# Will this change to a Trainium2 kernel pass its check?

The kernel runs 3 model parts in a row (internlm, longf, tinymoe) on the 8 cores of one Trainium2 chip. It is written with Tile and Bass and kept as a source tree under src/, which a build step joins into one file. The check builds it, runs it in the instruction-level simulator with the race detector on, and compares the outputs with a reference. The source before the change passes.

## The change

~~~diff
--- a/src/internlm/output.py
+++ b/src/internlm/output.py
@@ -1,5 +1,7 @@
 from src.common.matmul import accumulate
+from src.common.routes import IDS, rank
 from src.internlm.config import BLOCKS, CHUNKS, FIRST, MIX0_IN, MIX1_IN, STEPS, UNITS, block
+LAST = (6, 7)
 def blocks(k, n):
     lo, hi, bank = STEPS[n]
     return k.bank[bank][:, 0 : 128 * (hi - lo)].rearrange("p (b t) -> p b t", t=128)
@@ -22,11 +24,21 @@
     if n == 0:
         pe.wait_ge(s.x1r1, MIX1_IN)
 def block_pe(k, n, b, first=0, end=CHUNKS):
-    t, hi = k.t, STEPS[n][1]
+    t = k.t
     pairs = ((block(t.wo[:, c], b), t.mixT[:, c // 2, c % 2]) for c in range(first, end))
     last = accumulate(k.nc.tensor, one(k, n, b), pairs, new=False, done=end == CHUNKS)
-    if end == CHUNKS and (n == 0 or n == 1 and b == hi - 1):
-        last.then_inc(k.s.ob if n == 0 else k.s.oo, 1)
+    if n == 0:
+        last.then_inc(k.s.ob, 1)
+    return last
+def early_pe(k):
+    for arm in k.nc.tensor.switch_core_id(n=IDS):
+        for b in (3, 4) if rank(arm) not in LAST else ():
+            block_pe(k, 1, b)
+def late_pe(k):
+    for arm in k.nc.tensor.switch_core_id(n=IDS):
+        for b, lo in ((6, 12), (3, 0), (4, 0)) if rank(arm) in LAST else ((6, 12),):
+            last = block_pe(k, 1, b, lo)
+        last.then_inc(k.s.oo, 1)
 def first_pe(k, lo, hi):
     pe, t, y = k.nc.tensor, k.t, first_blocks(k)
     if lo == 0:
--- a/src/order/longf.py
+++ b/src/order/longf.py
@@ -11,8 +11,7 @@
     plan.load_up(k)
 def pe(k):
     first.begin_pe(k, 1)
-    for b in (3, 4):
-        first.block_pe(k, 1, b)
+    first.early_pe(k)
     for n in range(2):
         project.pe(k, n)
     warm.pe(k, 2, 7)
@@ -34,7 +33,7 @@
     first.block_pe(k, 1, 6, 4, 8)
     attend.turn_pe(k, 14)
     attend.mix_pe(k, 13)
-    first.block_pe(k, 1, 6, 8, 16)
+    first.block_pe(k, 1, 6, 8, 12)
     attend.turn_pe(k, 15)
     attend.mix_pe(k, 14)
     attend.mix_pe(k, 15)
--- a/src/order/mlp.py
+++ b/src/order/mlp.py
@@ -7,13 +7,13 @@
 def sp(k):
     scatter.out_sp(k)
     plan.load_down(k)
-    mplan.load_pieces(k, 3, 4)
     mlp.out_sp(k)
-    mplan.load_pieces(k, 4, 7)
+    mplan.load_pieces(k, 3, 6)
     parts.out_sp(k)
-    mplan.load_pieces(k, 7, 8)
+    mplan.load_pieces(k, 6, 8)
     enter.sent_sp(k)
 def pe(k):
+    first.late_pe(k)
     gates.pe(k)
     output.begin_pe(k)
     first.begin_pe(k, 2)
@@ -53,8 +53,8 @@
         enter.squares_act(k)
         enter.rms_act(k)
 def dve(k):
+    gates.diagonal_dve(k)
     first.dve(k, 1)
-    gates.diagonal_dve(k)
     gates.dve(k)
     output.dve(k)
     mlp.turned_dve(k)
~~~

## Review

The diff moves block work between early_pe and late_pe in src/internlm/output.py and swaps gates.diagonal_dve ahead of first.dve(k, 1) in src/order/mlp.py. This read of src/internlm/output.py is to find out which bank each step uses, who waits on s.ob and s.oo, and what first.dve reads.

~~~text
$ cat -n src/internlm/output.py | sed -n '1,75p'
1	from src.common.matmul import accumulate
2	from src.internlm.config import BLOCKS, CHUNKS, FIRST, MIX0_IN, MIX1_IN, STEPS, UNITS, block
3	def blocks(k, n):
4	    lo, hi, bank = STEPS[n]
5	    return k.bank[bank][:, 0 : 128 * (hi - lo)].rearrange("p (b t) -> p b t", t=128)
6	def one(k, n, b):
7	    return blocks(k, n)[:, b - STEPS[n][0]] if n else k.bank[STEPS[0][2][b]][:, 0:128]
8	def first_blocks(k):
9	    return k.bank[STEPS[2][2]][:, 128 : 128 + FIRST * BLOCKS].rearrange("p (b t) -> p b t", t=FIRST)
10	def begin_pe(k, n):
11	    pe, t, s, (lo, hi, _) = k.nc.tensor, k.t, k.s, STEPS[n]
12	    if n == 0:
13	        k.stream.wait(pe, "xo", "wo_first")
14	        pe.wait_ge(s.ex, UNITS)
15	    elif n == 1:
16	        k.stream.wait(pe, "wo_rest")
17	        pe.wait_ge(s.te, UNITS)
18	    else:
19	        pe.wait_ge(s.ys, 1)
20	    for b in range(lo, hi):
21	        pe.matmul(one(k, n, b), block(t.xo, b), t.ident, start=n == 0 or b == lo, stop=False, skip_group_check=True)
22	    if n == 0:
23	        pe.wait_ge(s.x1r1, MIX1_IN)
24	def block_pe(k, n, b, first=0, end=CHUNKS):
25	    t, hi = k.t, STEPS[n][1]
26	    pairs = ((block(t.wo[:, c], b), t.mixT[:, c // 2, c % 2]) for c in range(first, end))
27	    last = accumulate(k.nc.tensor, one(k, n, b), pairs, new=False, done=end == CHUNKS)
28	    if end == CHUNKS and (n == 0 or n == 1 and b == hi - 1):
29	        last.then_inc(k.s.ob if n == 0 else k.s.oo, 1)
30	def first_pe(k, lo, hi):
31	    pe, t, y = k.nc.tensor, k.t, first_blocks(k)
32	    if lo == 0:
33	        pe.wait_ge(k.s.x1r0, MIX0_IN)
34	    for b in range(lo, hi):
35	        x, ident = block(t.xo0, b), t.ident[0:FIRST, 0:FIRST]
36	        pe.matmul(y[:, b], x, ident, start=False, stop=False, skip_group_check=True)
37	        last = accumulate(pe, y[:, b], ((block(t.wo[:, c], b), t.mixT0[:, c // 2, c % 2]) for c in range(CHUNKS)), new=False)
38	    if hi == BLOCKS:
39	        last.then_inc(k.s.oo, 1)
40	def block_dve(k, b):
41	    dve, s = k.nc.vector, k.s
42	    dve.wait_ge(s.ob, b + 1)
43	    dve.tensor_copy(k.t.yT[:, b], one(k, 0, b)).then_inc(s.yb0, 1)
44	def dve(k, n):
45	    dve, t, (lo, hi, _) = k.nc.vector, k.t, STEPS[n]
46	    dve.wait_ge(k.s.oo, n)
47	    last = dve.tensor_copy(t.yT[:, lo:hi], blocks(k, n))
48	    if n == 2:
49	        last = dve.tensor_copy(t.yT0, first_blocks(k))
50	    last.then_inc(k.s.ys, 1)
~~~

Lines 3-50 show that each bank comes from STEPS, step 0 increments ob, step 1 and first_pe increment oo, and dve(k, 1) waits for oo at 1 and then increments ys, which begin_pe(k, 2) waits on at line 19. From the diff's third file, this read is to find out what stands ahead of first.dve and gates.pe on each engine in src/order/mlp.py.

~~~text
$ cat -n src/order/mlp.py | sed -n '1,75p'
1	from src.common import warm
2	from src.internlm import deliver
3	from src.internlm import output as first
4	from src.longf import finish, mlp, output, parts, plan, scatter
5	from src.tinymoe import enter, gates
6	from src.tinymoe import plan as mplan
7	def sp(k):
8	    scatter.out_sp(k)
9	    plan.load_down(k)
10	    mplan.load_pieces(k, 3, 4)
11	    mlp.out_sp(k)
12	    mplan.load_pieces(k, 4, 7)
13	    parts.out_sp(k)
14	    mplan.load_pieces(k, 7, 8)
15	    enter.sent_sp(k)
16	def pe(k):
17	    gates.pe(k)
18	    output.begin_pe(k)
19	    first.begin_pe(k, 2)
20	    first.block_pe(k, 2, 7)
21	    warm.pe(k, 6, 6)
22	    output.pe(k)
23	    first.first_pe(k, 0, 1)
24	    output.pair_pe(k)
25	    first.first_pe(k, 1, 4)
26	    mlp.turn_pe(k)
27	    first.first_pe(k, 4, 8)
28	    warm.pe(k, 22, 6)
29	    for q in range(3):
30	        mlp.up_pe(k, q)
31	    for tile in range(2):
32	        for q in range(3):
33	            mlp.down_pe(k, tile, q)
34	    deliver.pe(k)
35	    warm.pe(k, 22, 5)
36	    finish.pe(k)
37	    for _ in enter.owners(k.nc.tensor):
38	        warm.pe(k, 8, 5)
39	        enter.pair_pe(k)
40	        warm.pe(k, 3, 5)
41	        enter.pick_pe(k)
42	        warm.pe(k, 18, 5)
43	def act(k):
44	    output.act(k)
45	    k.nc.scalar.preload_act_table_set("gelu_apprx_tanh_and_others")
46	    for q in range(3):
47	        mlp.gelu_act(k, q)
48	    k.nc.scalar.preload_act_table_set("natural_log_exp_and_others")
49	    parts.copy_act(k)
50	    deliver.act(k)
51	    finish.act(k)
52	    for _ in enter.owners(k.nc.scalar):
53	        enter.squares_act(k)
54	        enter.rms_act(k)
55	def dve(k):
56	    first.dve(k, 1)
57	    gates.diagonal_dve(k)
58	    gates.dve(k)
59	    output.dve(k)
60	    mlp.turned_dve(k)
61	    first.dve(k, 2)
62	    output.rest_dve(k)
63	    parts.copy_dve(k)
64	    parts.add_dve(k)
65	    finish.dve(k)
66	    for _ in enter.owners(k.nc.vector):
67	        enter.scale_dve(k)
68	        enter.picked_dve(k)
69	def pool(k):
70	    mlp.share_pool(k)
71	    parts.pool(k, 0)
72	    parts.pool(k, 1)
73	    deliver.pool(k, range(3, 8))
74	    enter.pool(k)
75	    deliver.pool(k, range(3))
~~~

Lines 55-58 and 16-20 show first.dve(k, 1) ahead of gates.diagonal_dve and gates.pe ahead of first.begin_pe(k, 2), so the diff swaps two vector entries and puts late_pe before gates.pe. From the name gates in that hunk, what do gates.diagonal_dve, gates.pe and gates.dve wait on, read and write, and does diagonal_dve overwrite memory that the vector order used to protect?

~~~text
$ cat -n src/tinymoe/gates.py | sed -n '1,60p'
1	from src.common.types import ALU
2	from src.longf.config import FIRST_UNIT, UNITS
3	from src.tinymoe.config import EXPERTS, TOKENS
4	def diagonal_dve(k):
5	    dve, t, gp = k.nc.vector, k.t, k.s.gp
6	    k.stream.wait(dve, "gates")
7	    dve.wait_ge(k.s.idl, 16)
8	    dve.wait_ge(k.s.xl, 1)
9	    dve.tensor_copy(t.gtf, t.gt).then_inc(gp, 1)
10	    dve.wait_ge(gp, 1)
11	    for e in range(EXPERTS):
12	        last = dve.tensor_scalar(t.diag[:, e], t.ident[0:TOKENS, 0:TOKENS], t.gtf[:, e : e + 1], None, ALU.mult)
13	    last.then_inc(gp, 1)
14	def pe(k):
15	    pe, t, s = k.nc.tensor, k.t, k.s
16	    pe.wait_ge(s.gp, 2)
17	    pe.wait_ge(s.me, FIRST_UNIT + UNITS)
18	    pe.matmul(k.bank[7][:, 0 : EXPERTS * TOKENS], t.ones[0:TOKENS, :], t.diag.rearrange("t e u -> t (e u)"), start=True, stop=True).then_inc(s.gq, 1)
19	def dve(k):
20	    dve, t, s = k.nc.vector, k.t, k.s
21	    dve.wait_ge(s.gq, 1)
22	    dve.tensor_copy(t.gb.rearrange("p e t -> p (e t)"), k.bank[7][:, 0 : EXPERTS * TOKENS]).then_inc(s.gp, 1)
~~~

Lines 4-18 show that diagonal_dve writes gtf and diag and raises gp to 2, and gates.pe overwrites bank 7 from column 0 after gp at 2 and me. Formerly gp at 2 implied that first.dve(k, 1) had issued; after the swap it does not. Open hazards: bank 7 shared with step 1, gtf or diag over live bytes, oo counts, piece order on sp. Which bank does STEPS give step 1, and where are IDS and rank set?

~~~text
$ grep -rnE '^(STEPS|IDS|CHUNKS|BLOCKS|FIRST|MIX[01]_IN|UNITS|FIRST_UNIT|EXPERTS|TOKENS)\b|STEPS|def rank|bank\[7\]|s\.(oo|idl|xl|me)\b|\bgp\b' src
src/tinymoe/gates.py:5:    dve, t, gp = k.nc.vector, k.t, k.s.gp
src/tinymoe/gates.py:7:    dve.wait_ge(k.s.idl, 16)
src/tinymoe/gates.py:8:    dve.wait_ge(k.s.xl, 1)
src/tinymoe/gates.py:9:    dve.tensor_copy(t.gtf, t.gt).then_inc(gp, 1)
src/tinymoe/gates.py:10:    dve.wait_ge(gp, 1)
src/tinymoe/gates.py:13:    last.then_inc(gp, 1)
src/tinymoe/gates.py:16:    pe.wait_ge(s.gp, 2)
src/tinymoe/gates.py:17:    pe.wait_ge(s.me, FIRST_UNIT + UNITS)
src/tinymoe/gates.py:18:    pe.matmul(k.bank[7][:, 0 : EXPERTS * TOKENS], t.ones[0:TOKENS, :], t.diag.rearrange("t e u -> t (e u)"), start=True, stop=True).then_inc(s.gq, 1)
src/tinymoe/gates.py:22:    dve.tensor_copy(t.gb.rearrange("p e t -> p (e t)"), k.bank[7][:, 0 : EXPERTS * TOKENS]).then_inc(s.gp, 1)
src/tinymoe/config.py:2:EXPERTS = 5
src/tinymoe/config.py:3:CHUNKS = 12
src/tinymoe/config.py:4:BLOCKS = 4
src/tinymoe/plan.py:14:LOCAL = "gp gq rq xs hp hw hr hs mg mu sl sb hd dw yy pd pa sm su".split()
src/tinymoe/plan.py:27:        return [(s.oo, 2)]
src/tinymoe/enter.py:32:            out = k.bank[7][32 * h : 32 * h + 32, ROWS * c : ROWS * c + ROWS]
src/tinymoe/enter.py:38:    k.nc.vector.tensor_copy(k.t.hown.rearrange("p c t -> p (c t)"), k.bank[7][0:64, 0 : ROWS * CHUNKS]).then_inc(k.s.hw, 1)
src/internlm/turn.py:6:        pe.wait_ge(k.s.idl, 16)
src/internlm/config.py:1:TOKENS, WIDTH, HEAD = 640, 2048, 128
src/internlm/config.py:3:CHUNKS = 16
src/internlm/config.py:6:UNITS = TILES * GROUP
src/internlm/config.py:7:FIRST = 32
src/internlm/config.py:9:BLOCKS = 8
src/internlm/config.py:10:STEPS = ((0, 3, (0, 5, 2)), (3, 7, 1), (7, 8, 1))
src/internlm/config.py:11:MIX0_IN, MIX1_IN = 8 * 2, 4 * 8 + 4 * 4
src/internlm/output.py:2:from src.internlm.config import BLOCKS, CHUNKS, FIRST, MIX0_IN, MIX1_IN, STEPS, UNITS, block
src/internlm/output.py:4:    lo, hi, bank = STEPS[n]
src/internlm/output.py:7:    return blocks(k, n)[:, b - STEPS[n][0]] if n else k.bank[STEPS[0][2][b]][:, 0:128]
src/internlm/output.py:9:    return k.bank[STEPS[2][2]][:, 128 : 128 + FIRST * BLOCKS].rearrange("p (b t) -> p b t", t=FIRST)
src/internlm/output.py:11:    pe, t, s, (lo, hi, _) = k.nc.tensor, k.t, k.s, STEPS[n]
src/internlm/output.py:25:    t, hi = k.t, STEPS[n][1]
src/internlm/output.py:29:        last.then_inc(k.s.ob if n == 0 else k.s.oo, 1)
src/internlm/output.py:39:        last.then_inc(k.s.oo, 1)
src/internlm/output.py:45:    dve, t, (lo, hi, _) = k.nc.vector, k.t, STEPS[n]
src/internlm/output.py:46:    dve.wait_ge(k.s.oo, n)
src/internlm/attend.py:32:    softmax.mix_pe(k, u, k.bank[7][:, 0:128], [k.t.v[:, j] for j in range(i + 1)], [(k.s.ve, i + 1), (k.s.me, u)])
src/internlm/attend.py:35:    mix, mine = k.bank[7][:, 0:128], k.t.mine[:, i]
src/internlm/gather.py:7:        g.wait_ge(s.me, GROUP * (i + 1))
src/internlm/gather.py:14:        g.wait_ge(s.me, GROUP)
src/common/routes.py:4:IDS = 128
(52 lines in all)
~~~

STEPS at config.py:10 puts steps 1 and 2 in bank 1, while gates.py:18 and 22 use bank 7, so these lines show no shared bank there. IDS is 128; rank did not show. src/tinymoe/plan.py:27 waits for oo at 2. From that line and the moved load_pieces, what guards each piece, which piece carries gates, and where do gtf and diag appear?

~~~text
$ cat -n src/tinymoe/plan.py | sed -n '1,80p'
1	from src.common.arena import R1, R2, R4, SLOTS
2	from src.common.stream import SHORT
3	from src.common.types import BF, F32
4	from src.internlm.config import TILES
5	from src.tinymoe.config import CHUNKS, PIECES
6	PLACES = {
7	    "h": (R1 + 41600, (128, 3, 12, 32), BF), "y2": (R2 + 28288, (96, 1536), BF), "part": (R2 + 3712, (128, 12, 96), BF),
8	    "sg": (R2 + 19072, (128, 2, 4, 96), F32), "hid3": (R2 + 12928, (128, 2, 4, 96), BF),
9	    "got": (R4, (128, 8, 96), BF), "goth": (R4 + 1536, (64, 8, 96), BF), "gm": (R4 + 6400, (128, 12), BF), "gt": (R4 + 6432, (96, 5), BF),
10	    "gtf": (R4 + 6464, (96, 5), F32), "gb": (R4 + 6496, (128, 5, 96), F32), "xn": (R4 + 8416, (128, 384), BF), "hown": (R4 + 9184, (64, 12, 32), BF), "hx": (R1 + 14464, (64, 3, 12, 32), BF),
11	    "tb": (R4 + 9952, (96, 192), BF), "diag": (R2 + 3712, (96, 5, 96), BF),
12	    **{f"piece{j}": (SLOTS[j % len(SLOTS)], (128, 4, 1536) if kind == "down" else (128, 12, 512), BF) for j, (kind, _) in enumerate(PIECES)},
13	}
14	LOCAL = "gp gq rq xs hp hw hr hs mg mu sl sb hd dw yy pd pa sm su".split()
15	REMOTE = ["x5r", "x6r", "x7r"]
16	SENT = ["x5s", "x6s", "x7s"]
17	EARLY = 8
18	def room(k, j):
19	    s = k.s
20	    if j == 0:
21	        return [(s.tx, 6), (s.sq, 9)]
22	    if j < 3:
23	        return [(s.tx, 2 * TILES), (s.sq, 3 * TILES), (s.acc, TILES)]
24	    if j == 3:
25	        return [(s.pv, 10)]
26	    if j < 7:
27	        return [(s.oo, 2)]
28	    if j < 10:
29	        return [(s.lo, 1), (s.up, 3), (s.dn, 2)][: j - 6]
30	    return [(s.mg, 1), (s.mu, 1), (s.mg, 2), (s.mu, 2), (s.dw, 1)][j - 10 : j - 9]
31	def load_small(k):
32	    k.stream.load("gates", (k.t.gt, k.ins["tinymoe_gates"][:]))
33	    k.stream.load("gm", (k.t.gm, k.ins["tinymoe_g_m"].rearrange("(p c) -> p c", c=CHUNKS)))
34	def load_pieces(k, lo, hi):
35	    for j in range(lo, hi):
36	        kind, e = PIECES[j]
37	        dst, src = getattr(k.t, f"piece{j}"), k.ins["tinymoe_w_" + kind][e]
38	        if kind == "down":
39	            src, step = src.rearrange("(f p) n -> p f n", p=128), 1
40	        else:
41	            src, step = src.rearrange("(p c) n -> p c n", c=CHUNKS), 2 if j < EARLY else 4
42	        for sem, value in room(k, j):
43	            k.nc.sync.wait_ge(sem, value)
44	        k.stream.load(f"piece{j}", *((dst[:, c : c + step], src[:, c : c + step]) for c in range(0, dst.shape[1], step)), cut=SHORT // 2 if j == 0 else SHORT if j < EARLY else None)
~~~

plan.py:11 puts diag at R2 + 3712, 960 bytes (5 * 96 * 2), so up to R2 + 4672; line 10 puts gtf at R4 + 6464; line 32 loads gates in load_small, not in the moved pieces. Which other tensors are placed at R2 and R4 over those bytes, as the names R2 and R4 in plan.py:7-11 suggest?

~~~text
$ grep -rnE '\bR[24]\b|\bSLOTS\b|^def rank' src
src/tinymoe/plan.py:1:from src.common.arena import R1, R2, R4, SLOTS
src/tinymoe/plan.py:7:    "h": (R1 + 41600, (128, 3, 12, 32), BF), "y2": (R2 + 28288, (96, 1536), BF), "part": (R2 + 3712, (128, 12, 96), BF),
src/tinymoe/plan.py:8:    "sg": (R2 + 19072, (128, 2, 4, 96), F32), "hid3": (R2 + 12928, (128, 2, 4, 96), BF),
src/tinymoe/plan.py:9:    "got": (R4, (128, 8, 96), BF), "goth": (R4 + 1536, (64, 8, 96), BF), "gm": (R4 + 6400, (128, 12), BF), "gt": (R4 + 6432, (96, 5), BF),
src/tinymoe/plan.py:10:    "gtf": (R4 + 6464, (96, 5), F32), "gb": (R4 + 6496, (128, 5, 96), F32), "xn": (R4 + 8416, (128, 384), BF), "hown": (R4 + 9184, (64, 12, 32), BF), "hx": (R1 + 14464, (64, 3, 12, 32), BF),
src/tinymoe/plan.py:11:    "tb": (R4 + 9952, (96, 192), BF), "diag": (R2 + 3712, (96, 5, 96), BF),
src/tinymoe/plan.py:12:    **{f"piece{j}": (SLOTS[j % len(SLOTS)], (128, 4, 1536) if kind == "down" else (128, 12, 512), BF) for j, (kind, _) in enumerate(PIECES)},
src/internlm/plan.py:1:from src.common.arena import A, B, R1, R4
src/internlm/plan.py:12:    "junk": (R4, (128, 2048), BF),
src/common/arena.py:4:R2 = R1 + 43904
src/common/arena.py:5:R4 = R2 + 41504
src/common/arena.py:6:A = R4 + 10336
src/common/arena.py:11:SLOTS = [A, A + PIECE, A + 2 * PIECE, R1 + 1664, *(zone + n * PIECE for zone in (B, C) for n in range(3))]
src/common/routes.py:7:def rank(arm):
src/longf/plan.py:1:from src.common.arena import C, R2
src/longf/plan.py:6:    "q": (R2, (128, 2, 256), BF), "kk": (R2 + 1024, (128, 2, 384), BF), "vv": (R2 + 2560, (128, 3, 192), BF),
src/longf/plan.py:7:    "lx": (R2 + 3712, (128, 2, 2, 3, 128), BF), "lown": (R2 + 8320, (128, 2, 3, 64), BF), "lmix": (R2 + 9088, (64, 3, 256), BF),
src/longf/plan.py:8:    "mixo": (R2 + 10624, (128, 6, 64), BF), "tmp": (R2 + 11392, (128, 384), F32), "x1": (R2 + 12928, (128, 384), F32),
src/longf/plan.py:9:    "x1b": (R2 + 14464, (128, 384), BF), "x1T": (R2 + 15232, (128, 3, 2, 64), BF), "xg": (R2 + 16000, (128, 4, 3, 2, 64), BF), "hid": (R2 + 19072, (128, 6, 256), BF),
src/longf/plan.py:10:    "part2": (R2 + 22144, (128, 2, 768), BF), "w3": (R2 + 22144, (128, 6, 128), BF), "got2": (R2 + 28288, (128, 4, 384), BF), "sum2": (R2 + 31360, (128, 2, 384), F32),
src/longf/plan.py:11:    "y1b": (R2 + 34432, (128, 384), BF), "rows": (R2 + 35200, (128, 1536), BF), "vec": (R2 + 38272, (128, 4, 384), BF),
src/longf/plan.py:12:    "bn": (R2 + 41408, (128, 6), F32), "mv": (R2 + 41440, (128, 2), F32),
src/longf/plan.py:13:    "ln": (R2 + 41472, (128, 8), F32),
src/longf/plan.py:15:    "wu": (C + 16128, (128, 6, 768), BF), "wd": (C + 25344, (128, 6, 768), BF), "y1": (R2 + 22144, (128, 8, 384), BF),
~~~

src/longf/plan.py:7 places lx at R2 + 3712, exactly where diag starts, while junk (internlm/plan.py:12) ends at R4 + 4096, below gtf. So diag overlaps lx. Who writes and reads lx, and what are xl and idl raised by?

~~~text
$ grep -rnE '\blx\b|\bxl\b|\bidl\b|t\.lx|\.ys\b|late|rank\(|owners\(k\.nc\.tensor|lown\b' src
src/tinymoe/gates.py:7:    dve.wait_ge(k.s.idl, 16)
src/tinymoe/gates.py:8:    dve.wait_ge(k.s.xl, 1)
src/tinymoe/reduce.py:2:from src.common.matmul import accumulate
src/tinymoe/reduce.py:15:            me, moves = rank(arm), {}
src/tinymoe/reduce.py:24:    accumulate(pe, y[:, 0:128], ((t.got[:, r], t.ident) for r in range(CORES)))
src/tinymoe/reduce.py:25:    accumulate(pe, y[:, 128:SLICE], ((t.goth[:, r], t.ident[0:64, 0:64]) for r in range(CORES)), new=False).then_inc(k.s.sm, 1)
src/tinymoe/reduce.py:34:        me = rank(arm)
src/tinymoe/reduce.py:39:        if rank(arm) < 3:
src/tinymoe/reduce.py:41:        if rank(arm) == 0:
src/tinymoe/enter.py:9:        if rank(arm) < SOURCES:
src/tinymoe/enter.py:41:        if rank(arm) < SOURCES:
src/tinymoe/enter.py:46:        if rank(arm) < SOURCES:
src/tinymoe/enter.py:48:            send_all(g, arm, {peer: [(t.hx[:, rank(arm)], t.hown, 0)] for peer in order(rank(arm))}, s.x5r, s.x5s, NEAR)
src/internlm/turn.py:6:        pe.wait_ge(k.s.idl, 16)
src/internlm/output.py:1:from src.common.matmul import accumulate
src/internlm/output.py:19:        pe.wait_ge(s.ys, 1)
src/internlm/output.py:27:    last = accumulate(k.nc.tensor, one(k, n, b), pairs, new=False, done=end == CHUNKS)
src/internlm/output.py:37:        last = accumulate(pe, y[:, b], ((block(t.wo[:, c], b), t.mixT0[:, c // 2, c % 2]) for c in range(CHUNKS)), new=False)
src/internlm/output.py:50:    last.then_inc(k.s.ys, 1)
src/internlm/plan.py:16:LOCAL = "idl con sq tx xe acc rp ra ve kt ke sc mx ex rc nm pt te pv me ob yb0 oo ys nt nv".split()
src/internlm/plan.py:42:        me = rank(arm)
src/internlm/plan.py:52:        lo, to, n = columns_of(rank(arm))[1]
src/internlm/deliver.py:7:    pe.wait_ge(s.ys, 2)
src/internlm/deliver.py:25:        me = rank(arm)
src/internlm/deliver.py:37:        if rank(arm) == 0:
src/internlm/gather.py:8:        me = rank(arm)
src/internlm/gather.py:15:        me = rank(arm)
src/common/routes.py:7:def rank(arm):
src/common/routes.py:10:    there = PhysicalAddress.from_phys(int(arm) - arm.pa.phys + logical_to_physical_core_id(arm.logical - rank(arm) + peer))
src/common/routes.py:15:    return peer // 4 == rank(arm) // 4
src/common/consts.py:16:    k.nc.scalar.dma_start(k.t.ident, k.nc.inline_tensor(np.eye(128, dtype=ml_dtypes.bfloat16), name="identity")[:]).then_inc(k.s.idl, 16)
src/common/consts.py:32:        me, way = rank(arm), 1 if rank(arm) < 4 else -1
src/common/matmul.py:1:def accumulate(pe, out, pairs, new=True, done=True):
src/common/exchange.py:24:            for engine, pieces in zip(engines, dealt(moves[peer], len(engines), rank(arm), rows)):
src/common/softmax.py:1:from src.common.matmul import accumulate
src/common/softmax.py:47:    accumulate(pe, mix, ((v, k.t.pT[:, u % 2, 128 * j : 128 * j + 128]) for j, v in enumerate(values))).then_inc(k.s.pv, 1)
src/order/mlp.py:37:    for _ in enter.owners(k.nc.tensor):
src/longf/parts.py:16:        me, moves = rank(arm), {}
src/longf/handover.py:9:        me = rank(arm)
src/longf/handover.py:11:        send_all(g, arm, {peer: [(t.lx[:, l, me % 2, b], t.yT[:, b], 0)] for peer in order(me)[::2]}, getattr(s, f"x2r{l}{b}"), s.x2s)
(58 lines in all)
~~~

handover.py:11 sends yT blocks into lx, and gates.py:8 waits xl, but the raise of xl did not show; idl is raised at common/consts.py:16. Within src/longf, who raises xl, who reads lx and with what semaphore, and who waits on the x2r counts?

~~~text
$ grep -rnE '\bxl\b|\.lx\b|x2r|\bowners|yT\b|\.oo\b|\.gp\b|\blown\b|bank\[[^0]*1\]|ys\b' src/longf
src/longf/handover.py:11:        send_all(g, arm, {peer: [(t.lx[:, l, me % 2, b], t.yT[:, b], 0)] for peer in order(me)[::2]}, getattr(s, f"x2r{l}{b}"), s.x2s)
src/longf/handover.py:22:                g.wait_ge(getattr(s, f"x2r{l}{b}"), X_IN)
src/longf/handover.py:24:        g.tensor_copy(t.lown, t.lx[:, l, :, :, lo : lo + 64]).then_inc(s.xl, 1)
src/longf/handover.py:29:            k.nc.sync.wait_ge(getattr(k.s, f"x2r{l}{b}"), X_IN)
src/longf/output.py:11:    pe.wait_ge(s.xl, 1)
src/longf/output.py:16:            pe.matmul(y[h].rearrange("t (q c) -> t c q", c=3)[:, c], t.lown[:, h, c], t.ident, start=False, stop=False, skip_group_check=True)
src/longf/mlp.py:53:            pe.wait_ge(s.ys, 2)
src/longf/mlp.py:54:            pe.wait_ge(s.gp, 3)
src/longf/project.py:23:    x = [t.lx[:, l, c // 3, c % 3] for c in range(CHUNKS)]
src/longf/project.py:27:            pe.wait_ge(getattr(s, f"x2r{l}{c}"), X_IN)
src/longf/plan.py:7:    "lx": (R2 + 3712, (128, 2, 2, 3, 128), BF), "lown": (R2 + 8320, (128, 2, 3, 64), BF), "lmix": (R2 + 9088, (64, 3, 256), BF),
src/longf/plan.py:17:LOCAL = "lk lq ld la xl wj lo st pr rs ct xb xf xt xv up ge dn dc dd zz yb".split()
src/longf/plan.py:18:REMOTE = [*(f"x2r{l}{b}" for l in range(2) for b in range(3)), "x2h", "x3r", "x4r", "x4b", "y1c", "y1r"]
~~~

handover.py:24 raises xl after the Pool copy of lx into lown, and longf/project.py:23 also reads lx. gates.py:8 covers the Pool copy; the PE reads were formerly covered by the oo wait at output.py:46 ahead of diagonal_dve. In src/order/longf.py, what do the PE and vector queues run between project.pe and mlp, so that diag may still be ordered after the lx reads?

~~~text
$ cat -n src/order/longf.py | sed -n '1,75p'
1	from src.common import warm
2	from src.internlm import gather
3	from src.internlm import output as first
4	from src.longf import attend, handover, plan, project, scatter
5	from src.tinymoe import plan as mplan
6	def sp(k):
7	    handover.out_sp(k)
8	    mplan.load_pieces(k, 1, 2)
9	    plan.load_output(k)
10	    mplan.load_pieces(k, 2, 3)
11	    plan.load_up(k)
12	def pe(k):
13	    first.begin_pe(k, 1)
14	    for b in (3, 4):
15	        first.block_pe(k, 1, b)
16	    for n in range(2):
17	        project.pe(k, n)
18	    warm.pe(k, 2, 7)
19	    for u in (10, 11, 12):
20	        attend.scores_pe(k, u)
21	    attend.turn_pe(k, 10)
22	    first.block_pe(k, 1, 5, 0, 6)
23	    attend.turn_pe(k, 11)
24	    attend.mix_pe(k, 10)
25	    first.block_pe(k, 1, 5, 6, 12)
26	    attend.turn_pe(k, 12)
27	    attend.mix_pe(k, 11)
28	    first.block_pe(k, 1, 5, 12, 16)
29	    attend.mix_pe(k, 12)
30	    for u in (13, 14, 15):
31	        attend.scores_pe(k, u)
32	    first.block_pe(k, 1, 6, 0, 4)
33	    attend.turn_pe(k, 13)
34	    first.block_pe(k, 1, 6, 4, 8)
35	    attend.turn_pe(k, 14)
36	    attend.mix_pe(k, 13)
37	    first.block_pe(k, 1, 6, 8, 16)
38	    attend.turn_pe(k, 15)
39	    attend.mix_pe(k, 14)
40	    attend.mix_pe(k, 15)
41	def act(k):
42	    for n in range(2):
43	        project.act(k, n)
44	    for step, u in zip("xxtxttxxtxtt", (10, 11, 10, 12, 11, 12, 13, 14, 13, 15, 14, 15)):
45	        (attend.exp_act if step == "x" else attend.turned_act)(k, u)
46	def dve(k):
47	    for n in range(2):
48	        project.dve(k, n)
49	    steps = {"m": attend.max_dve, "w": attend.weigh_dve, "o": attend.mixed_dve}
50	    for step, u in zip("mmwmwowoommwmwowoo", (10, 11, 10, 12, 11, 10, 12, 11, 12, 13, 14, 13, 15, 14, 13, 15, 14, 15)):
51	        steps[step](k, u)
52	def pool(k):
53	    handover.sent_pool(k)
54	    handover.halo_pool(k)
55	    gather.first_pool(k)
56	    scatter.pool(k)
57	PROGRAMS = (sp, pool, pe, act, dve)
~~~

The same hazard, diag over lx, turns on when the PE reads of lx finish and which semaphore they raise. From longf/project.py:23-27, which instruction reads lx, what does it increment and who waits for that increment on the vector engine?

~~~text
$ cat -n src/longf/project.py | sed -n '1,60p'
1	from src.common.matmul import accumulate
2	from src.common.types import ACT, ALU
3	from src.longf.config import B_3, B_K, B_Q, B_V, CHUNKS, SCALE, X_IN
4	ORDER = (1, 0)
5	KBANK, QBANK = (2, 5), (3, 6)
6	def join_pool(k):
7	    g, t = k.nc.gpsimd, k.t
8	    k.stream.wait(g, "heads")
9	    for n, w in enumerate((t.wq2, t.wk2)):
10	        g.tensor_copy(t.w3[:, :, 64 * n : 64 * n + 64], w[:, :, 128:192]).then_inc(k.s.wj, 1)
11	def pe(k, n):
12	    pe, t, s, l = k.nc.tensor, k.t, k.s, ORDER[n]
13	    if n == 0:
14	        k.stream.wait(pe, "heads", "biases")
15	        pe.wait_ge(s.ex, 10)
16	        pe.wait_ge(s.yb0, 3)
17	        pe.wait_ge(s.wj, 2)
18	    ones, row = t.ones[64:65, :], lambda at, lo, hi: t.rows[64:65, at + lo : at + hi]
19	    kacc, qacc = k.bank[KBANK[n]], k.bank[QBANK[n]]
20	    biases = [(kacc[:, 0:128], row(B_K, 0, 128), ones), (kacc[:, 128:256], row(B_3, 0, 128), ones), (qacc[:, 0:128], row(B_Q, 0, 128), ones), (qacc[:, 128:320], ones, row(B_V, 0, 192))]
21	    for j, (out, left, right) in enumerate(biases):
22	        pe.matmul(out, left, right, start=j % 2 == 0, stop=False, skip_group_check=True)
23	    x = [t.lx[:, l, c // 3, c % 3] for c in range(CHUNKS)]
24	    order = [c + h for c in range(3) for h in (0, 3)]
25	    for n, c in enumerate(order):
26	        if n % 2 == 0:
27	            pe.wait_ge(getattr(s, f"x2r{l}{c}"), X_IN)
28	        ends = n == CHUNKS - 1
29	        pe.matmul(kacc[:, 0:128], t.wk2[:, c, 0:128], x[c], start=False, stop=ends, skip_group_check=True)
30	        last = pe.matmul(kacc[:, 128:256], t.w3[:, c], x[c], start=False, stop=ends, skip_group_check=True)
31	    last.then_inc(s.lk, 1)
32	    accumulate(pe, qacc[:, 0:128], ((t.wq2[:, c, 0:128], x[c]) for c in order), new=False)
33	    accumulate(pe, qacc[:, 128:320], ((x[c], t.wv2[:, c]) for c in order), new=False).then_inc(s.lq, 1)
34	def dve(k, n):
35	    dve, t, l, acc = k.nc.vector, k.t, ORDER[n], k.bank[KBANK[n]]
36	    here = slice(128 * l, 128 * l + 128)
37	    dve.wait_ge(k.s.lk, n + 1)
38	    dve.tensor_copy(t.kk[:, 0, here], acc[:, 0:128])
39	    dve.tensor_copy(t.kk[0:64, 1, here], acc[64:128, 128:256])
40	    dve.tensor_scalar(t.q[0:64, 1, here], acc[0:64, 128:256], SCALE, None, ALU.mult).then_inc(k.s.ld, 1)
41	def act(k, n):
42	    a, t, l, acc = k.nc.scalar, k.t, ORDER[n], k.bank[QBANK[n]]
43	    a.wait_ge(k.s.lq, n + 1)
44	    a.activation(t.q[:, 0, 128 * l : 128 * l + 128], acc[:, 0:128], ACT.Copy, scale=SCALE)
45	    a.copy(t.vv[:, l], acc[:, 128:320]).then_inc(k.s.la, 1)
~~~

project.py:29-33 are the PE reads of lx, ahead of scores_pe in longf.py:16-20; project.dve waits lk alone, raised before lines 32-33, so the wait of max_dve decides that hazard. gates.pe waits gp, so output.begin_pe formerly also followed the read of bank 1. Which banks does src/longf use, and what does max_dve in attend wait on?

~~~text
$ grep -rnE 'bank\[|BANKS?\b.*=|^[A-Z0-9_, ]+ = .*[(]|dve\.wait_ge|def (max|weigh|mixed|scores|begin)_|softmax\.|stream\.load' src/longf
src/longf/parts.py:25:    dve.wait_ge(k.s.x4b, PART_IN)
src/longf/parts.py:27:    dve.wait_ge(k.s.xf, 1)
src/longf/parts.py:28:    dve.wait_ge(zz, 1)
src/longf/parts.py:30:    dve.wait_ge(zz, 2)
src/longf/config.py:10:LOCAL_TILE = ({1: 0, 2: 1}, {4: 0, 3: 1})
src/longf/config.py:11:LOCAL_TOKEN = (0, 64, 128, 192, 128, 192, 0, 64)
src/longf/output.py:5:    return [k.bank[0][64 * h : 64 * h + 64, 0:HALF] for h in range(2)]
src/longf/output.py:6:def begin_pe(k):
src/longf/output.py:27:    dve, t, s, y = k.nc.vector, k.t, k.s, k.bank[0][:, 0:HALF]
src/longf/output.py:29:    dve.wait_ge(s.lo, 1)
src/longf/mlp.py:6:ROWS = (2, 3, 5)
src/longf/mlp.py:27:    pe, t, s, acc = k.nc.tensor, k.t, k.s, k.bank[ROWS[q]]
src/longf/mlp.py:44:    k.nc.scalar.activation(k.t.hid[:, 2 * q : 2 * q + 2].rearrange("p f t -> p (f t)"), k.bank[ROWS[q]], ACT.Gelu_apprx_tanh).then_inc(k.s.ge, 1)
src/longf/project.py:4:ORDER = (1, 0)
src/longf/project.py:5:KBANK, QBANK = (2, 5), (3, 6)
src/longf/project.py:19:    kacc, qacc = k.bank[KBANK[n]], k.bank[QBANK[n]]
src/longf/project.py:35:    dve, t, l, acc = k.nc.vector, k.t, ORDER[n], k.bank[KBANK[n]]
src/longf/project.py:37:    dve.wait_ge(k.s.lk, n + 1)
src/longf/project.py:42:    a, t, l, acc = k.nc.scalar, k.t, ORDER[n], k.bank[QBANK[n]]
src/longf/plan.py:17:LOCAL = "lk lq ld la xl wj lo st pr rs ct xb xf xt xv up ge dn dc dd zz yb".split()
src/longf/plan.py:18:REMOTE = [*(f"x2r{l}{b}" for l in range(2) for b in range(3)), "x2h", "x3r", "x4r", "x4b", "y1c", "y1r"]
src/longf/plan.py:23:    k.stream.load("heads", *heads)
src/longf/plan.py:25:    k.stream.load("biases", *((k.t.rows[64:65, at : at + hi - lo], k.ins["longf_" + n][lo:hi].unsqueeze(0)) for at, n, lo, hi in parts))
src/longf/plan.py:30:    k.stream.load("bo", (t.rows[0:1, 768:1536], row("b_o", 0, 768)))
src/longf/plan.py:31:    k.stream.load("vec", *((t.vec[64 * h : 64 * h + 64, j], half(n, h)) for j, n in enumerate(("g_a", "b_a", "g_m", "b_m")) for h in range(2)))
src/longf/plan.py:32:    k.stream.load("bup", (t.rows[0:1, 0:768], row("b_up", 0, 768)))
src/longf/plan.py:33:    k.stream.load("bdown", (t.rows[32:33, 0:768], row("b_down", 0, 768)))
src/longf/plan.py:36:    k.stream.load(name, *((dst[:, c], src[:, c]) for c in range(6)), cut=SHORT)
src/longf/finish.py:17:    dve.wait_ge(s.zz, 3)
src/longf/attend.py:7:def scores_bank(k, u):
src/longf/attend.py:8:    return k.bank[(5, 6, 0)[(u - FIRST_UNIT) % 3]]
src/longf/attend.py:9:def scores_pe(k, u):
src/longf/attend.py:19:    softmax.scores_pe(k, u, scores_bank(k, u), [(k.t.q[rows, b, 128 * t : 128 * t + 128], k.t.kk[rows, b, 0:n], 0)], masks, free)
src/longf/attend.py:20:def max_dve(k, u):
src/longf/attend.py:21:    softmax.max_dve(k, u, scores_bank(k, u), where(u)[2])
src/longf/attend.py:23:    softmax.exp_act(k, u, scores_bank(k, u), where(u)[2])
src/longf/attend.py:24:def weigh_dve(k, u):
src/longf/attend.py:25:    softmax.weigh_dve(k, u, where(u)[2])
src/longf/attend.py:27:    softmax.turn_pe(k, u, where(u)[2], k.bank16[4 - 2 * (u % 2)], [(k.s.te, u - 1)])
src/longf/attend.py:29:    softmax.turned(k, u, where(u)[2], k.bank16[4 - 2 * (u % 2)], k.nc.scalar)
(44 lines in all)
~~~

longf/output.py:5 uses bank 0 and no bank 1 line showed in src/longf, so output.begin_pe does not touch step 1's bank in those lines; attend.py:20-21 leads max_dve into softmax. In src/common, what does softmax.max_dve wait on and scores_pe raise, and do loads of stream share a semaphore that the moved load_pieces could mix up?

~~~text
$ grep -rnE 's\.(sc|pv|mx|me)\b|def (max_dve|scores_pe|mix_pe|wait|load|__init__|rank|accumulate)|self\.|alloc_sem|for .* in pairs|return last|dma_start\(' src/common
src/common/arena.py:23:    def __init__(self, tensors):
src/common/arena.py:24:        self.tensors, self.used = tensors, set()
src/common/arena.py:26:        self.used.add(name)
src/common/arena.py:27:        return self.tensors[name]
src/common/stream.py:3:    def __init__(self, nc, tc):
src/common/stream.py:4:        self.nc, self.ring = nc, [tc.alloc_semaphore(f"ring{n}") for n in range(RING)]
src/common/stream.py:5:        self.numbers, self.next = {}, 0
src/common/stream.py:7:        assert name not in self.numbers, name
src/common/stream.py:8:        self.numbers[name] = range(self.next, self.next + count)
src/common/stream.py:9:        self.next += count
src/common/stream.py:10:        return self.numbers[name]
src/common/stream.py:13:            self.nc.sync.wait_ge(self.ring[n % RING], 16 * (n // RING))
src/common/stream.py:14:        self.nc.sync.dma_start(dst, src, max_dma_last_dim=cut).then_inc(self.ring[n % RING], 16)
src/common/stream.py:15:    def load(self, name, *parts, cut=None):
src/common/stream.py:16:        for n, (dst, src) in zip(self.book(name, len(parts)), parts):
src/common/stream.py:17:            self.start(n, dst, src, cut)
src/common/stream.py:18:    def wait(self, engine, *names):
src/common/stream.py:20:            for part in range(len(self.numbers[name])):
src/common/stream.py:21:                self.wait_part(engine, name, part)
src/common/stream.py:22:    def wait_part(self, engine, name, part):
src/common/stream.py:23:        n = self.numbers[name][part]
src/common/stream.py:24:        engine.wait_ge(self.ring[n % RING], 16 * (n // RING + 1))
src/common/routes.py:7:def rank(arm):
src/common/consts.py:16:    k.nc.scalar.dma_start(k.t.ident, k.nc.inline_tensor(np.eye(128, dtype=ml_dtypes.bfloat16), name="identity")[:]).then_inc(k.s.idl, 16)
src/common/matmul.py:1:def accumulate(pe, out, pairs, new=True, done=True):
src/common/matmul.py:5:    return last
src/common/softmax.py:3:def scores_pe(k, u, s, parts, masks, free):
src/common/softmax.py:10:    last.then_inc(k.s.sc, 1)
src/common/softmax.py:11:def max_dve(k, u, s, n):
src/common/softmax.py:12:    k.nc.vector.wait_ge(k.s.sc, u + 1)
src/common/softmax.py:13:    k.nc.vector.tensor_reduce(k.t.stat[:, u, 0:1], s[:, 0:n], X, ALU.max, negate=True).then_inc(k.s.mx, 1)
src/common/softmax.py:18:    act.wait_ge(k.s.mx, u + 1)
src/common/softmax.py:38:        engine.wait_ge(k.s.pv, u - 1)
src/common/softmax.py:42:def mix_pe(k, u, mix, values, free):
src/common/softmax.py:47:    accumulate(pe, mix, ((v, k.t.pT[:, u % 2, 128 * j : 128 * j + 128]) for j, v in enumerate(values))).then_inc(k.s.pv, 1)
src/common/softmax.py:49:    engine.wait_ge(k.s.pv, u + 1)
src/common/softmax.py:51:    copy(dst, mix).then_inc(k.s.me, 1)
~~~

softmax.py:10-12 answers that max_dve waits sc, raised by scores_pe, and stream.py:13-14 makes each load wait for the ring slot's previous load. That closes diag over lx on the PE side. Left unread are the placement of wo and mixT, the bodies of mlp.out_sp and parts.out_sp, and the core switch. Does the check bear out a pass with those open?

## Verdict

1. Blocks 3 and 4 of step 1 move on ranks 6 and 7, and chunks 12 to 15 of block 6 on every rank, into late_pe; diagonal_dve precedes first.dve(k, 1); pieces 3 and 6 load later.
2. The heaviest risk is diag (R2 + 3712) over lx at the same offset. Formerly oo, waited at output.py:46, followed the PE reads. Now xl (handover.py:24) covers the Pool copy, and the vector queue has run max_dve, waiting sc (softmax.py:10-12) from scores_pe, which follows project.pe on PE (longf.py:16-20). Closed.
3. gp at 2 no longer implies that step 1 was read. Gates use bank 7 and step 1 bank 1 (config.py:10); longf/output.py:5 uses bank 0, and begin_pe(2) waits ys (line 19). Closed.
4. Count oo: late_pe raises it once per core, first_pe once later on the same PE queue. The waits keep their meaning. Closed.
5. Deadlock: diagonal_dve waits for gates, idl and xl, none raised by late_pe, which has no wait in the diff; oo precedes gates.pe. Closed.
6. Ring slots stay ordered by stream.py:13. Later pieces keep their guards. Whether mlp.out_sp or parts.out_sp could block them was not read: open, likely harmless.
7. Placement of wo and mixT was not read: open, but block_pe(2, 7) and first_pe read wo later and block_pe(2, 7) reads mixT later. The change likely passes.

Forecast: passes.

## The check

~~~text
tile_stack_internlm_longf_tinymoe.py: 44 modules, 1645 lines
Relative error of output 0 in the simulator: 3.439e-03
Relative error of output 1 in the simulator: 5.693e-03
Relative error of output 2 in the simulator: 6.909e-03
1 passed
~~~

## What the pass rests on

The check passed, so the open points (placement of wo and mixT, the out_sp bodies, the core switch) did no harm in that run. The change rests much on where late_pe raises oo, since dve(k, 1) then copies blocks 3 to 6. What exact lines place that increment in the changed file?

~~~text
$ cat -n src/internlm/output.py | sed -n '24,62p'
24	    if n == 0:
25	        pe.wait_ge(s.x1r1, MIX1_IN)
26	def block_pe(k, n, b, first=0, end=CHUNKS):
27	    t = k.t
28	    pairs = ((block(t.wo[:, c], b), t.mixT[:, c // 2, c % 2]) for c in range(first, end))
29	    last = accumulate(k.nc.tensor, one(k, n, b), pairs, new=False, done=end == CHUNKS)
30	    if n == 0:
31	        last.then_inc(k.s.ob, 1)
32	    return last
33	def early_pe(k):
34	    for arm in k.nc.tensor.switch_core_id(n=IDS):
35	        for b in (3, 4) if rank(arm) not in LAST else ():
36	            block_pe(k, 1, b)
37	def late_pe(k):
38	    for arm in k.nc.tensor.switch_core_id(n=IDS):
39	        for b, lo in ((6, 12), (3, 0), (4, 0)) if rank(arm) in LAST else ((6, 12),):
40	            last = block_pe(k, 1, b, lo)
41	        last.then_inc(k.s.oo, 1)
42	def first_pe(k, lo, hi):
43	    pe, t, y = k.nc.tensor, k.t, first_blocks(k)
44	    if lo == 0:
45	        pe.wait_ge(k.s.x1r0, MIX0_IN)
46	    for b in range(lo, hi):
47	        x, ident = block(t.xo0, b), t.ident[0:FIRST, 0:FIRST]
48	        pe.matmul(y[:, b], x, ident, start=False, stop=False, skip_group_check=True)
49	        last = accumulate(pe, y[:, b], ((block(t.wo[:, c], b), t.mixT0[:, c // 2, c % 2]) for c in range(CHUNKS)), new=False)
50	    if hi == BLOCKS:
51	        last.then_inc(k.s.oo, 1)
52	def block_dve(k, b):
53	    dve, s = k.nc.vector, k.s
54	    dve.wait_ge(s.ob, b + 1)
55	    dve.tensor_copy(k.t.yT[:, b], one(k, 0, b)).then_inc(s.yb0, 1)
56	def dve(k, n):
57	    dve, t, (lo, hi, _) = k.nc.vector, k.t, STEPS[n]
58	    dve.wait_ge(k.s.oo, n)
59	    last = dve.tensor_copy(t.yT[:, lo:hi], blocks(k, n))
60	    if n == 2:
61	        last = dve.tensor_copy(t.yT0, first_blocks(k))
62	    last.then_inc(k.s.ys, 1)
~~~

Lines 39-41 raise oo after the last of blocks 6, 3 and 4 on ranks 6 and 7, so the increment after block 4 is what dve at line 58 relies on. Raised after block 6 instead, it would leave blocks 3 and 4 unguarded. Does the race detector in the libraries cover PSUM?

~~~text
$ grep -rnE 'RaceCondition|SemaphoreRace|[Rr]ace.detect|happens.before' lib/concourse
(library or docs, not printed)
~~~

The grep over lib/concourse pointed to race_detector.pyi, lines 41-44, which name exceptions for a plain race, a semaphore race and a PSUM bank conflict; it did not show the ordering rule. This trial moves the oo increment of late_pe from the last block to block 6. Does the run then report a race on bank 1?

The oo increment in late_pe comes after the last of blocks 6, 3 and 4 on ranks 6 and 7, and first.dve(k, 1) waits for it before it copies blocks 3 to 6 from bank 1 into yT. Raised after block 6 instead, it leaves the 32 matmuls of blocks 3 and 4 on those ranks (16 chunks each) unordered with that copy. The vector engine should read bank 1 while PE still accumulates there, so the race detector should stop the run on ranks 6 and 7; the other six ranks should be unaffected because block 6 is their last block.

~~~diff
--- a/src/internlm/output.py
+++ b/src/internlm/output.py
@@ -38,7 +38,8 @@
     for arm in k.nc.tensor.switch_core_id(n=IDS):
         for b, lo in ((6, 12), (3, 0), (4, 0)) if rank(arm) in LAST else ((6, 12),):
             last = block_pe(k, 1, b, lo)
-        last.then_inc(k.s.oo, 1)
+            if b == 6:
+                last.then_inc(k.s.oo, 1)
 def first_pe(k, lo, hi):
     pe, t, y = k.nc.tensor, k.t, first_blocks(k)
     if lo == 0:
~~~

The build should succeed and the run should stop with a data race, likely RaceCondition or PsumBankConflict, between matmuls of blocks 3 or 4 and the copy of bank 1 into yT, on workers 7 and 8.

~~~text
tile_stack_internlm_longf_tinymoe.py: 44 modules, 1646 lines
E   concourse.bass_interp.WorkerRaceCondition: Worker process crashed during simulation: 7 (exit code 1), 8 (exit code 1)
E   Worker 7 raised bass_rust.PsumBankConflict: PSUM bank conflict (core 6): DVE READ(banks) and the earlier PE WRITE(banks) both use PSUM bank 1, partitions 0-31, and nothing orders them: the earlier instruction is PE instruction #658 and engine DVE is only synchronized with PE instructions through #633. Two engines may not access one 2048-byte PSUM bank within the same 32-partition quadrant at the same time, reads included and whether or not their bytes overlap (here partitions 0-127 on PE and 0-127 on DVE): the bank is one single-ported RAM per partition and the hardware does not arbitrate. On trn2 the NEFF runs to completion and NRT reports TRAINIUM_NC_ERROR_TYPE_PSUM_COLLISION (NRT_EXEC_COMPLETED_WITH_ERR, code 1004), a colliding read can return corrupted data and a colliding Activation or DVE write is mostly dropped; measured for every pairing of a PE write, an Activation read or write and a DVE read or write in one block, clean across quadrants and across banks. Order the two with a semaphore wait, or put them on different banks. (neuron-cc's scheduler fences such pairs, in a 
E   Prior Instruction I-17506 :  PE Matmult out=[dt.float32@banks_set+640:[[4096, 128], [1, 128]]] in=[dt.bfloat16@timed_kernel/mixT_134_set+1024:[[2048, 128], [1, 128]], dt.bfloat16@timed_kernel/wo_133_set+8704:[[16384, 128], [1, 128]]] start_tensor_calc=False stop_tensor_calc=False tile_size=(128, 128) tile_position=(0, 0)  layer=timed_kernel
E   Current Instruction I-22920 : DVE TensorCopy wait:S[oo]>=1 out=[dt.bfloat16@timed_kernel/yT_124_set+384:[[1024, 128], [1, 512]]] in=[dt.float32@banks_set+512:[[4096, 128], [1, 512]]]  update:S[ys]++1 layer=timed_kernel
E   Prior WRITE AP: PhysicalAccessPattern(ap=[[4096, 128], [1, 128]], offset=640, dtype=dt.float32, dynamic_ap_info=None, memref='banks', memsetref='banks_set', shape_register=None, bass_ap=None)
E   Current READ AP: PhysicalAccessPattern(ap=[[4096, 128], [1, 512]], offset=512, dtype=dt.float32, dynamic_ap_info=None, memref='banks', memsetref='banks_set', shape_register=None, bass_ap=None)
E   Prior Instruction Traceback:
E     File "test_sim_stack_internlm_longf_tinymoe.py", line 1161, in test_tile_stack_internlm_longf_tinymoe
E       _rtest()
E     File "test_sim_stack_internlm_longf_tinymoe.py", line 867, in test_tile_stack_internlm_longf_tinymoe
E       _ret = tile_stack_internlm_longf_tinymoe_kernel(tc, ins, outs)
E     File "src/main.py:44, in tile_stack_internlm_longf_tinymoe_kernel
E       section(k, name, programs, begun and getattr(k.s, begun), {n: getattr(k.s, sem) for n, sem in outputs.items()})
E     File "src/main.py:25, in section
E       program(k)
E     File "src/order/mlp.py:16, in order_mlp__pe
E       internlm_output__late_pe(k)
E     File "src/internlm/output.py:40, in internlm_output__late_pe
E       last = internlm_output__block_pe(k, 1, b, lo)
E     File "src/internlm/output.py:29, in internlm_output__block_pe
E       last = common_matmul__accumulate(k.nc.tensor, internlm_output__one(k, n, b), pairs, new=False, done=end == internlm_config__CHUNKS)
E     File "src/common/matmul.py:4, in common_matmul__accumulate
E       last = pe.matmul(out, left, right, start=new and n == 0, stop=done and n == len(pairs) - 1, skip_group_check=True)
E   Current Instruction Traceback:
E     File "test_sim_stack_internlm_longf_tinymoe.py", line 1161, in test_tile_stack_internlm_longf_tinymoe
E       _rtest()
E     File "test_sim_stack_internlm_longf_tinymoe.py", line 867, in test_tile_stack_internlm_longf_tinymoe
E       _ret = tile_stack_internlm_longf_tinymoe_kernel(tc, ins, outs)
E     File "src/main.py:44, in tile_stack_internlm_longf_tinymoe_kernel
E       section(k, name, programs, begun and getattr(k.s, begun), {n: getattr(k.s, sem) for n, sem in outputs.items()})
E     File "src/main.py:25, in section
E       program(k)
E     File "src/order/mlp.py:57, in order_mlp__dve
E       internlm_output__dve(k, 1)
E     File "src/internlm/output.py:60, in internlm_output__dve
E       last = dve.tensor_copy(t.yT[:, lo:hi], internlm_output__blocks(k, n))
E   (The other workers' errors are in this exception's `raised`, and on stderr.)
1 failed
~~~

## Why

In src/internlm/output.py, late_pe runs blocks 3 and 4 after the rest of block 6 on ranks 6 and 7 and raises oo after the last of them; dve(k, 1) waits for oo at 1 before it copies blocks 3 to 6 from bank 1 into yT. With oo raised after block 6 instead, workers 7 and 8 crashed, and worker 7 reported PsumBankConflict between a PE matmul from late_pe and that copy. The runs do not isolate the earlier diagonal_dve, whose diag starts where lx does, nor the later loads of pieces 3 and 6. In these runs the copy of bank 1 held with oo raised after the last matmul into blocks 3 to 6, and failed with oo raised while such matmuls were still to come.

Read before the verdict: src/internlm/output.py:1-75, src/order/mlp.py:1-75, src/tinymoe/gates.py:1-60, src/tinymoe/plan.py:1-80, src/order/longf.py:1-75, src/longf/project.py:1-60.
